# Will this change to a Trainium2 kernel pass its check?

The kernel runs 3 model parts in a row (falcon, hunyuan, whisper) on the 8 cores of one Trainium2 chip. It is written with Tile and Bass and kept as a source tree under src/, which a build step joins into one file. The check builds it, runs it in the instruction-level simulator with the race detector on, and compares the outputs with a reference. The source before the change passes.

## The change

~~~diff
--- a/src/common/ffn.py
+++ b/src/common/ffn.py
@@ -55,4 +55,13 @@
         if us == SENT:
             return
         yield us
+def lagged(gens, lag):
+    waiting = []
+    for gen in gens:
+        yield from until_sent(gen)
+        waiting.append(gen)
+        if len(waiting) > lag:
+            yield from waiting.pop(0)
+    for gen in waiting:
+        yield from gen
 
--- a/src/common/stream.py
+++ b/src/common/stream.py
@@ -42,6 +42,8 @@
             self.tiles[load.name] = tile
     def load(self, tile, src):
         self.env.nc.sync.dma_start(out=tile, in_=src)
+    def small(self, tile, src):
+        self.env.nc.gpsimd.dma_start(out=tile, in_=src)
     def side(self, load, at):
         tile = self.env.tile(load.name, load.shape, BF, at)
         for dst, src in load.parts:
@@ -53,7 +55,7 @@
     def take(self, name):
         assert name in self.tiles, f"{name} has no room yet; ring holds {[e[0] for e in self.live]}"
         return self.tiles[name]
-    def done(self, *names):
+    def done(self, *names, last=None):
         self.live = [e for e in self.live if e[0] not in names]
-        self.pump()
+        self.pump(last)
 
--- a/src/common/vectors.py
+++ b/src/common/vectors.py
@@ -1,38 +1,44 @@
 from src.common.types import BF, F32
-def columns(env, name, entries, span, temp, bank):
-    nc = env.nc
-    counts = [v.shape[0] // w for _, v, w in entries]
-    total = sum(counts)
-    assert total <= 128
-    raw = env.tile(name + "_raw", [total, 128], BF, temp)
-    out = env.tile(name + "_col", [128, total], F32, span)
-    if any(w < 128 for _, _, w in entries):
-        nc.vector.memset(raw[:], 0.0)
-    at, views = 0, {}
-    for (key, v, w), n in zip(entries, counts):
-        env.stream.load(raw[at:at + n, 0:w], v[:].rearrange("(k p) -> k p", p=w))
-        views[key] = out[:, at:at + n]
-        at += n
-    turned = env.bank(name + "_ps", [128, total], BF, bank)
-    nc.tensor.transpose(turned[:], raw[:], env.consts.ident[0:total, 0:total])
-    nc.vector.tensor_copy(out[:], turned[:])
-    return views
+class Columns:
+    def __init__(self, env, name, entries, temp):
+        self.env, self.name, self.entries = env, name, entries
+        self.counts = [v.shape[0] // w for _, v, w in entries]
+        self.total = sum(self.counts)
+        assert self.total <= 128
+        self.raw = env.tile(name + "_raw", [self.total, 128], BF, temp)
+        if any(w < 128 for _, _, w in entries):
+            env.nc.gpsimd.memset(self.raw[:], 0.0)
+        at = 0
+        for (_, v, w), n in zip(entries, self.counts):
+            env.stream.small(self.raw[at:at + n, 0:w], v[:].rearrange("(k p) -> k p", p=w))
+            at += n
+    def turn(self, span, bank):
+        env, nc = self.env, self.env.nc
+        out = env.tile(self.name + "_col", [128, self.total], F32, span)
+        ps = env.bank(self.name + "_ps", [128, self.total], BF, bank)
+        nc.tensor.transpose(ps[:], self.raw[:], env.consts.ident[0:self.total, 0:self.total])
+        nc.vector.tensor_copy(out[:], ps[:])
+        at, views = 0, {}
+        for (key, _, _), n in zip(self.entries, self.counts):
+            views[key] = out[:, at:at + n]
+            at += n
+        return views
 def row(env, name, v, span):
     n = v.shape[0]
     t = env.tile(name, [1, n], BF, span)
-    env.stream.load(t[:], v[:].unsqueeze(0))
+    env.stream.small(t[:], v[:].unsqueeze(0))
     return t
 def rows_of(env, name, vs, span):
     t = env.tile(name, [1, sum(v.shape[0] for v in vs)], BF, span)
     at = 0
     for v in vs:
-        env.stream.load(t[:, at:at + v.shape[0]], v[:].unsqueeze(0))
+        env.stream.small(t[:, at:at + v.shape[0]], v[:].unsqueeze(0))
         at += v.shape[0]
     return t
 def spread(env, name, v, p, span):
     n = v.shape[0]
     t = env.tile(name, [p, n], BF, span)
-    env.stream.load(t[:], v[:].unsqueeze(0).broadcast_to([p, n]))
+    env.stream.small(t[:], v[:].unsqueeze(0).broadcast_to([p, n]))
     return t
 def add_row(env, ps, bias, rows, start=True, stop=False):
     env.nc.tensor.matmul(ps, env.consts.ones[0:1, 0:rows], bias, start=start, stop=stop)
--- a/src/falcon/alibi.py
+++ b/src/falcon/alibi.py
@@ -6,7 +6,7 @@
     g.memset(plan.k[E:E + 2, :, :], 1.0)
     g.memset(plan.q[E:K_AUG, :, :], 0.0)
     slope = env.tile("f_slope", [HEADS, 1], BF, temp)
-    env.stream.load(slope[:], env.ins["falcon_slope"][:].unsqueeze(1))
+    env.stream.small(slope[:], env.ins["falcon_slope"][:].unsqueeze(1))
     pos = env.tile("f_pos", [HEADS, T], F32, temp)
     g.iota(pos[:], pattern=[[1, T]], base=0, channel_multiplier=0, allow_small_or_imprecise_dtypes=True)
     slope_f = env.tile("f_slope_f", [HEADS, 1], F32, temp)
--- a/src/falcon/ffn.py
+++ b/src/falcon/ffn.py
@@ -1,11 +1,11 @@
 from src.common import ffn
-from src.common.ffn import until_sent
+from src.common.ffn import lagged, until_sent
 from src.common.owners import OWN2, REST
 from src.common.types import ALU
 from src.falcon.config import KD, MH, NEXT_M, PIECE
 FIRST = ((0, 3), (3, 3), (6, 3), (9, 2))
 LATER = ((NEXT_M, 3), (NEXT_M + 3, 2))
-SLOT, SENDS, RECVS = 3 * OWN2 * 8 * 2, 4, 3
+SLOT, SENDS, RECVS = 3 * OWN2 * 8 * 2, 4, 4
 def up(env, cols, h, hid, banks):
     for m in range(MH):
         ffn.up(env, lambda k: env.stream.take(f"f_wup{k // 4 * 4}")[:, k % 4, 128 * m:128 * m + 128], KD, h, slice(0, 8), m, hid,
@@ -23,18 +23,13 @@
             self.env.nc.vector.tensor_tensor(self.y[rows, c], ps, self.x1[rows, c], ALU.add)
         return self.sums.run(pieces, m0, count, rows, close, *how)
     def first(self, *how):
-        behind = None
-        for m0, count in FIRST:
-            gen = self.run(self.next, m0, count, slice(0, OWN2), *how)
-            yield from until_sent(gen)
-            if behind:
-                yield from behind
-            behind = gen
+        gens = [self.run(self.next, m0, count, slice(0, OWN2), *how) for m0, count in FIRST]
+        yield from lagged(gens[:-1], 1)
+        yield from until_sent(gens[-1])
         self.env.fill(7.0)
-        yield from behind
+        yield from gens[-1]
     def later(self, *how):
-        for m0, count in LATER:
-            yield from self.run(self.next, m0, count, slice(0, OWN2), *how)
-        for m0 in (0, 8):
-            yield from self.run(self.rest, m0, 8, slice(OWN2, OWN2 + REST), *how)
+        gens = [self.run(self.next, m0, count, slice(0, OWN2), *how) for m0, count in LATER]
+        gens += [self.run(self.rest, m0, 8, slice(OWN2, OWN2 + REST), *how) for m0 in (0, 8)]
+        return lagged(gens, len(gens))
 
--- a/src/falcon/stages.py
+++ b/src/falcon/stages.py
@@ -2,7 +2,7 @@
 from src.common.order import merge, run
 from src.common.owners import BLOCKS, rows_in_order
 from src.common.types import BF, F32
-from src.common.vectors import columns, row, spread
+from src.common.vectors import Columns, row, spread
 from src.falcon import ffn, mix, qkv
 from src.falcon.alibi import constant_rows
 from src.falcon.attend import Attend
@@ -20,9 +20,8 @@
         env, plan, ins = self.env, self.plan, self.env.ins
         span = plan.rest.again()
         n1 = Norm1(env, span)
-        cols = self.cols = columns(env, "f_vec", [
-            ("g_a", ins["falcon_g_a"], 128), ("b_a", ins["falcon_b_a"], 128), ("b_q", ins["falcon_b_q"], 128),
-            ("b_k", ins["falcon_b_k"], 128), ("b_up", ins["falcon_b_up"], 128)], plan.small, span, 7)
+        vec = [(n, ins[f"falcon_{n}"], 128) for n in ("g_a", "b_a", "b_q", "b_k", "b_up")]
+        cols = self.cols = Columns(env, "f_vec", vec, span).turn(plan.small, 7)
         bv = row(env, "f_bv", ins["falcon_b_v"], plan.small)
         xs = [n1.fetch(0)]
         env.stream.pump("f_wq1")
@@ -88,6 +87,7 @@
         self.norm = Norm2(env, self.own, self.x1, self.gain, self.bias, plan.small, plan.rest.start + 4096)
         mix.project(env, self.all_mix, self.b_o, self.norm, (0, 1, 2, 3))
         self.norm.finish()
+        env.fill(6.0)
     def send(self):
         env = self.env
         span = self.plan.rest.again()
@@ -97,10 +97,14 @@
         self.slots = span.again_from()
         self.alls = [env.tile("f_h2all", [128, 8, KD, PIECE], BF, span) for _ in range(4)]
         mine = Span(self.plan.att.start + 12 * 1024, 4096)
-        for q in range(4):
+        self.norm.send(0, self.alls[0], mine, 4)
+        env.stream.hold(self.alls[0][:])
+        env.stream.done(*[f"f_wo1{r}" for r in range(8)], last=f"f_wup{KD - 4}")
+        for q in range(1, 4):
             self.norm.send(q, self.alls[q], mine, 4 + q % 2)
         env.stream.hold(self.alls[3][:])
-        env.stream.done(*[f"f_wo1{r}" for r in range(8)])
+        env.stream.pump()
+        env.fill(8.0)
     def up(self):
         env = self.env
         for h, hid in zip(self.alls, (self.hid_x[:, :, 0:256], self.hid_x[:, :, 256:512], self.hid_y, self.hid_b)):
--- a/src/hunyuan/ffn.py
+++ b/src/hunyuan/ffn.py
@@ -24,19 +24,19 @@
                              bias[:, m:m + 1], banks[(m * groups + g) % len(banks)])
             if last and m % 3 == 2:
                 env.stream.done(f"h_wup{m - 2}")
-    def down(self, bias, chunks, span, banks, sum_banks, stream=None):
+    def down(self, bias, chunks, recvs, span, banks, sum_banks, stream=None):
         env, n = self.env, self.n
-        size, slots = max(c for _, c in chunks) * n * 8 * 2, self.bytes.again() if len(chunks) > 1 else span
-        at = [slots.take(size) for _ in range(4 if len(chunks) > 1 else 2)]
-        half = len(at) // 2
-        sums = ffn.Sums(env, lambda m, c: env.stream.take(f"h_wdn{m // 2 * 2}")[:, m % 2, c], MH, bias, at[:half], at[half:])
+        size, sends = max(c for _, c in chunks) * n * 8 * 2, self.bytes.again() if len(chunks) > 1 else span
+        send_at = [sends.take(size) for _ in chunks]
+        recv_at = [recvs.take(size) for _ in range(recvs.left // size)]
+        sums = ffn.Sums(env, lambda m, c: env.stream.take(f"h_wdn{m // 2 * 2}")[:, m % 2, c], MH, bias, send_at, recv_at)
         temp = env.tile(self.name + "_yt", [n, 512], F32, span)
         def close(ps, c):
             t = temp[:, 0:c.stop - c.start]
             env.nc.vector.tensor_tensor(t, ps, self.gate[0:n, c], ALU.mult)
             env.nc.vector.tensor_tensor(self.y[:, c], t, self.x[0:n, c], ALU.add)
-        for m0, count in chunks:
-            yield from sums.run(self.pieces, m0, count, slice(0, n), close, banks, sum_banks, stream)
+        gens = [sums.run(self.pieces, m0, count, slice(0, n), close, banks, sum_banks, stream) for m0, count in chunks]
+        return gens[0] if len(gens) == 1 else ffn.lagged(gens, len(recv_at))
 ALL_CHUNKS = ((0, D // 128),)
 assert NEXT + MORE == 96 and CHUNKS
 
--- a/src/hunyuan/self_attn.py
+++ b/src/hunyuan/self_attn.py
@@ -3,12 +3,12 @@
 from src.hunyuan.config import E, M_ROW, MINE, OWN, T, TILES
 HALF = T // 2
 class SelfAttention:
-    def __init__(self, env, q, k, v, span):
+    def __init__(self, env, q, k, v, span, exps):
         self.env, self.q, self.k, self.v = env, q, k, v
         self.low, self.inv = ([env.tile(n, [128, TILES], F32, span) for _ in range(MINE)] for n in ("h_low", "h_inv"))
         self.pad = [env.tile("h_pad", [128, TILES, M_ROW + 2], BF, span) for _ in range(MINE)]
         self.rows = env.tile("h_rows", [128, TILES, MINE, E], BF, span)
-        self.p_at = [span.take(TILES * T * 2) for _ in range(2)]
+        self.p_at = [exps.take(TILES * T * 2) for _ in range(2)]
         for t in self.pad:
             env.nc.gpsimd.memset(t[:], 0.0)
     def row_max(self, head, bank_pairs):
--- a/src/hunyuan/stages.py
+++ b/src/hunyuan/stages.py
@@ -5,7 +5,7 @@
 from src.common.owners import BLOCKS, MORE, NEXT, rows_in_order
 from src.common.turn import turn_all
 from src.common.types import ALU, BF, F32
-from src.common.vectors import add_row, columns, row, rows_of
+from src.common.vectors import Columns, add_row, row, rows_of
 from src.hunyuan import cross, cross_kv, modulate, plan, qkv
 from src.hunyuan.config import (BLOCKS3, CHUNKS, D, E, EPS, HEADS, KD, M_ROW, MEM, MH, MINE, N4, OWN, ROOT, SCALE, T,
                                 TILES, V_W)
@@ -21,16 +21,18 @@
         env.stream.side(w_ckv, temp)
         self.text = cross_kv.inputs(env, temp)
         self.cond = modulate.inputs(env, temp)
+        self.vec = (Columns(env, "h_gain", [(n, ins[f"hunyuan_g_{n}"], E) for n in ("qn", "kn", "cqn", "ckn")], self.small),
+                    Columns(env, "h_bup", [("b", ins["hunyuan_b_up"], 128)], self.small))
         env.stream.side(w_mod, self.keep.start)
     def before(self, temp, banks):
-        env, ins, keep = self.env, self.env.ins, self.keep
+        env, keep = self.env, self.keep
         span = temp.sub(6 * 1024)
         temp = temp.sub(temp.left)
-        g = columns(env, "h_gain", [(n, ins[f"hunyuan_g_{n}"], E) for n in ("qn", "kn", "cqn", "ckn")], self.small, span, banks[0])
+        g = self.vec[0].turn(self.small, banks[0])
         for n in g:
             env.nc.vector.tensor_scalar_mul(g[n], g[n], ROOT * (SCALE if "q" in n else 1.0))
         self.gain = {n: v[0:E, :] for n, v in g.items()}
-        self.b_up = columns(env, "h_bup", [("b", ins["hunyuan_b_up"], 128)], self.small, span, banks[0])["b"]
+        self.b_up = self.vec[1].turn(self.small, banks[0])["b"]
         yield 0.1
         every = yield from modulate.compute(env, *self.cond, span, banks)
         self.k_all = env.tile("h_k_all", [E, 8, MINE, MEM], BF, keep)
@@ -49,6 +51,8 @@
     def attention(self, work):
         env, nc = self.env, self.env.nc
         span = work.again()
+        self.late_rows = [row(env, f"h_b{n}", env.ins[f"hunyuan_b_{n}"], span) for n in ("cq", "co", "down")]
+        later = span.at
         q, k = (env.tile(n, [128, MINE, T], BF, span) for n in ("h_q", "h_k"))
         v = env.tile("h_v", [128, TILES, MINE, V_W], BF, span)
         nc.gpsimd.memset(q[64:128, :, :], 0.0)
@@ -59,9 +63,10 @@
         all_mix = [env.tile("h_all_mix", [E, 8, OWN], BF, span) for _ in range(MINE)]
         self.x1 = env.tile("h_x1", [OWN, D], F32, work.end - D * 4)
         self.xb = env.tile("h_xb", [OWN, D], BF, work.end - D * 6)
-        self.work = Span(work.start, work.end - D * 6 - work.start)
-        project = qkv.Project(env, self.h, self.rows[0], (self.gain["qn"], self.gain["kn"]), q, k, v, span)
-        att = SelfAttention(env, q, k, v, span)
+        self.work = Span(later, work.end - D * 6 - later)
+        both = span.sub(2 * TILES * T * 2)
+        project = qkv.Project(env, self.h, self.rows[0], (self.gain["qn"], self.gain["kn"]), q, k, v, both.again())
+        att = SelfAttention(env, q, k, v, span, both.again())
         ps = project.multiply(0, (0, 1, 2, 3), 4)
         for pair in range(qkv.PAIRS):
             n = project.norm(pair, ps)
@@ -107,10 +112,10 @@
             nc.gpsimd.tensor_tensor(self.x1[:, c], temp[:, c], x[:, c], ALU.add)
         env.stream.done(*[f"h_wo{r}" for r in range(8)])
     def cross_attention(self):
-        env, ins, nc = self.env, self.env.ins, self.env.nc
+        env, nc = self.env, self.env.nc
         span = self.work.again()
         span.take(D * 4)
-        b_cq, b_co = (row(env, f"h_b{n}", ins[f"hunyuan_b_{n}"], span) for n in ("cq", "co"))
+        b_cq, b_co, self.b_down = self.late_rows
         x_t, mix_t = (env.tile(n, [128, KD, OWN], BF, span) for n in ("h_xt", "h_mixt"))
         q_t = env.tile("h_cq", [128, HEADS, OWN], BF, span)
         mix = env.tile("h_cmix", [OWN, HEADS, E], BF, span)
@@ -139,7 +144,6 @@
         cross.output(env, mix_t, lambda k: env.stream.take(names[k])[:, 0, :], b_co, names, take, (0, 1, 2))
     def norm3(self, span, temp):
         env, nc = self.env, self.env.nc
-        self.b_down = row(env, "h_bdn", env.ins["hunyuan_b_down"], span)
         self.next_t = env.tile("h_next_t", [128, KD, NEXT], BF, span)
         self.more_t = env.tile("h_more_t", [128, KD, MORE], BF, span)
         self.x_more = env.tile("h_x_more", [MORE, D], F32, span)
@@ -157,26 +161,26 @@
                 c = slice(k, k + 1)
                 env.evac.affine(dst[:, k, :], parts[k // 6][:, k % 6, t0:t0 + n], self.mod[4][:, c], self.mod[3][:, c])
         nc.gpsimd.dma_start(out=self.x_more[:], in_=self.x1[NEXT:OWN, :])
-    def feed_next(self, y, span, more, banks, sum_banks):
-        self.y_next = y
+    def feed_next(self, y, span, more, rest, banks, sum_banks):
+        self.y_next, recvs = y, span.again()
         part = Part(self.env, "h_next", NEXT, self.x1, self.gates[1], y)
         part.gather(self.next_t, span)
-        self.send_more(more)
+        self.send_more(more, rest)
         self.env.fill(5.0)
         run(part.up(self.b_up, 1, span, banks))
-        down = part.down(self.b_down, ALL_CHUNKS, span, banks, sum_banks)
+        down = part.down(self.b_down, ALL_CHUNKS, span.sub(MH * 2 * NEXT * 8 * 2), span, banks, sum_banks)
         run(until_sent(down))
-        self.env.filler.add(self.feed_more(more, (6, 7), (6, 7)))
+        self.env.filler.add(self.feed_more(rest, recvs, (6, 7), (6, 7)))
         self.env.fill(5.0)
         run(down)
-    def send_more(self, span):
-        self.y_more = self.env.tile("h_y_more", [MORE, D], BF, span)
+    def send_more(self, span, rest):
+        self.y_more = self.env.tile("h_y_more", [MORE, D], BF, rest)
         self.more = Part(self.env, "h_more", MORE, self.x_more, self.gates[1], self.y_more)
         self.more.gather(self.more_t, span, "late")
-    def feed_more(self, span, banks, sum_banks):
+    def feed_more(self, span, recvs, banks, sum_banks):
         env = self.env
         yield from self.more.up(self.b_up, 2, span, banks, last=True)
-        yield from self.more.down(self.b_down, CHUNKS, span, banks, sum_banks, "late")
+        yield from self.more.down(self.b_down, CHUNKS, recvs, span, banks, sum_banks, "late")
         env.stream.done(*[f"h_wdn{m}" for m in range(0, MH, 2)])
         self.every = env.nc.dram_tensor("hunyuan_every", [8, OWN, D], BF, addr_space="Shared")
         env.exchange.run([(self.every[:, 0:NEXT, :], self.y_next[:], {"repeat": "R p f -> S R p f"}),
--- a/src/schedule.py
+++ b/src/schedule.py
@@ -41,7 +41,7 @@
         falcon.send()
         falcon.up()
         env.filler.finish()
-        env.filler.add(falcon.down_later((6, 7), (4, 5)))
+        env.filler.add(falcon.down_later((6, 7), (6, 7)))
         falcon.down_first(hand_over.again())
         hunyuan.attention_input(falcon.y[0:OWN, 0:D], Span(work.end - 12 * 1024, 12 * 1024), free.again())
         env.filler.finish()
@@ -49,20 +49,21 @@
         early = Span(falcon.plan.att.end, work.end - 12 * 1024 - falcon.plan.att.end)
         mems = early.sub(7680)
         whisper = Whisper(env, Span(work.start, free.end - work.start - 2560))
-        whisper.fetch(*spots)
-        env.filler.add(whisper.before((mems.start, mems.start + 2560), (mems.start + 5120, free.end - 2560), Span(spots[0] + 6400, 1792), (6, 7)))
+        whisper.fetch(*spots, Span(spots[0] + 6400, 1792))
+        env.filler.add(whisper.before((mems.start, mems.start + 2560), (mems.start + 5120, free.end - 2560), (6, 7)))
         early = Span(mems.end, early.end - mems.end)
         hunyuan.attention(early)
         hunyuan.cross_attention()
-        hunyuan.norm3(hunyuan.work.again(), Span(hunyuan.work.start + 44 * 1024, 6 * 1024))
-        falcon.store()
-        parts = Span(hunyuan.work.start + 11 * 1024, 40 * 1024)
-        hunyuan.feed_next(env.tile("h_y_next", [NEXT, D], BF, hand_over.start), parts.sub(10752), parts, (0, 1, 2), (3, 4, 5))
+        span = hunyuan.work.again()
+        kept = span.sub(7808)
+        parts = span.sub(10752), span.sub(16896), Span(free.end - 2560, mems.end - free.end + 2560)
+        hunyuan.norm3(kept, Span(span.at, 6 * 1024))
+        hunyuan.feed_next(env.tile("h_y_next", [NEXT, D], BF, hand_over.start), *parts, (0, 1, 2), (3, 4, 5))
         x_at = hand_over.start + D * 2
         x = env.tile("w_x", [WT, WD], BF, x_at)
         env.exchange.gather(x[:], hunyuan.y_next[:, 0:WD], "R p f -> S (R p) f")
         env.fill(5.0)
-        whisper.run(x, x_at, Span(hunyuan.keep.start, 8192 + 5760), Span(parts.end, work.end - parts.end))
+        whisper.run(x, x_at, falcon.store, Span(hunyuan.keep.start, 8192 + 5760), Span(span.at, work.end - span.at))
         env.filler.finish()
         hunyuan.store()
 
--- a/src/whisper/ffn.py
+++ b/src/whisper/ffn.py
@@ -6,7 +6,8 @@
     nc = env.nc
     width = MH * 64
     w = env.stream.take("w_wup")
-    hid = env.tile("w_hid", [T, 2 * width], BF, span)
+    hid_at = span.take(4 * width)
+    hid = env.tile("w_hid", [T, 2 * width], BF, hid_at)
     for n in range(2):
         c = slice(width * n, width * n + width)
         ps = env.bank("w_up_ps", [T, width], F32, banks[n])
@@ -16,6 +17,7 @@
         nc.scalar.activation(hid[:, c], ps[:], ACTF.Gelu_apprx_tanh)
     env.stream.done("w_wup")
     env.fill(1.0)
+    later = span.at
     hid_t = env.tile("w_hid_t", [128, MH, T], BF, span)
     turn_all(env, hid_t, hid, T, 128, MH, banks[2:3])
     w = env.stream.take("w_wdn")
@@ -32,8 +34,8 @@
     add_row(env, ps[:], b_down[:], T)
     for r in range(8):
         nc.tensor.matmul(ps[:], env.consts.ident[0:T, 0:T], recv[:, r, :], start=False, stop=r == 7)
-    mine = env.tile("w_sum", [T, SLICE], F32, span)
-    every = env.tile("w_every", [T, 8, SLICE], F32, span)
+    mine = env.tile("w_sum", [T, SLICE], F32, hid_at)
+    every = env.tile("w_every", [T, 8, SLICE], F32, later)
     nc.vector.tensor_copy(mine[:], ps[:])
     env.exchange.gather(every[:], mine[:])
     nc.vector.tensor_tensor(y[:], every[:].rearrange("p s c -> p (s c)"), x[:], ALU.add)
--- a/src/whisper/stages.py
+++ b/src/whisper/stages.py
@@ -1,6 +1,6 @@
 from src.common.norms import norm_turn
 from src.common.types import BF, F32
-from src.common.vectors import columns, row, rows_of
+from src.common.vectors import Columns, row, rows_of
 from src.whisper import cross, cross_kv, ffn, plan, self_attn, wide
 from src.whisper.config import D, E, EPS, G, HEADS, K_AUG, KD, MEM, R_TILES, SCALE, T, V_W
 class Whisper:
@@ -8,22 +8,23 @@
         self.env, self.keep = env, keep
         self.k_t = env.tile("w_ck_t", [128, HEADS, MEM], BF, keep)
         self.v = env.tile("w_cv", [128, R_TILES, HEADS, V_W], BF, keep)
-    def fetch(self, k_at, v_at):
-        for load, at in zip(plan.loads_before(self.env.ins), (k_at, v_at)):
-            self.env.stream.side(load, at)
-    def before(self, mem_at, mem_t_at, temp, banks):
+    def fetch(self, k_at, v_at, temp):
         env, ins = self.env, self.env.ins
+        for load, at in zip(plan.loads_before(ins), (k_at, v_at)):
+            env.stream.side(load, at)
         vec = [(n, ins[f"whisper_{n}"], 128) for n in ("g_a", "b_a", "g_c", "b_c", "g_m", "b_m")]
-        self.cols = columns(env, "w_vec", vec, self.keep, temp, banks[0])
-        cb = env.ins["whisper_b_ck"]
+        cb = ins["whisper_b_ck"]
+        self.vec = [Columns(env, "w_vec", vec, temp), Columns(env, "w_bck2", [("b", cb[0:256], 128)], temp),
+                    Columns(env, "w_bck1", [("b", cb[256:G], 64)], temp)]
+        self.b_cv = row(env, "w_bcv", ins["whisper_b_cv"], temp)
+    def before(self, mem_at, mem_t_at, banks):
+        env = self.env
+        self.cols, two, one = (v.turn(self.keep, banks[0]) for v in self.vec)
         b_ck = env.tile("w_bck", [128, 3], F32, self.keep)
-        two = columns(env, "w_bck2", [("b", cb[0:256], 128)], self.keep, temp, banks[0])["b"]
-        one = columns(env, "w_bck1", [("b", cb[256:G], 64)], self.keep, temp, banks[0])["b"]
-        env.nc.vector.tensor_copy(b_ck[:, 0:2], two)
-        env.nc.vector.tensor_copy(b_ck[:, 2:3], one)
-        b_cv = row(env, "w_bcv", ins["whisper_b_cv"], temp)
-        yield from cross_kv.run(env, b_cv, b_ck[:], self.k_t, self.v, mem_at, mem_t_at, banks)
-    def run(self, x, y_at, keep, span):
+        env.nc.vector.tensor_copy(b_ck[:, 0:2], two["b"])
+        env.nc.vector.tensor_copy(b_ck[:, 2:3], one["b"])
+        yield from cross_kv.run(env, self.b_cv, b_ck[:], self.k_t, self.v, mem_at, mem_t_at, banks)
+    def run(self, x, y_at, quiet, keep, span):
         env, ins, nc, cols = self.env, self.env.ins, self.env.nc, self.cols
         x1 = env.tile("w_x1", [T, D], F32, keep)
         b_cq, b_up, b_down = (row(env, f"w_b{n}", ins[f"whisper_b_{n}"], keep) for n in ("cq", "up", "down"))
@@ -56,6 +57,7 @@
         env.fill(1.0)
         self_attn.to_rows(env, q_t, ps[0], SCALE, t, 4)
         env.fill(1.0)
+        quiet()
         cross.attend(env, q_t, self.k_t, self.v, mix, t, 1, 4, (0, 4), 5)
         t = temp.again()
         every = wide.gather_mix(env, mix, t, 4)
~~~

## Review

The change moves small loads to another queue, lags the sums and relocates many tiles. What does src/schedule.py set as the spans and the order of the stages?

~~~text
$ cat -n src/schedule.py | sed -n '1,75p'
1	from src.common.arena import Arena, Span
2	from src.common.consts import Consts
3	from src.common.env import Env
4	from src.common.evac import Evac
5	from src.common.exchange import Exchange
6	from src.common.order import Fill
7	from src.common.owners import NEXT
8	from src.common.stream import Stream
9	from src.common.types import BF, ENG
10	from src.falcon import plan as falcon_plan
11	from src.falcon.stages import Falcon
12	from src.hunyuan import plan as hunyuan_plan
13	from src.hunyuan.config import D, OWN
14	from src.hunyuan.stages import Hunyuan
15	from src.whisper import plan as whisper_plan
16	from src.whisper.config import D as WD, T as WT
17	from src.whisper.stages import Whisper
18	SBUF = 212736
19	CONST, HAND, KEEP, RING = 2560, 5632, 27 * 1024, 60 * 1024
20	def run(tc, ins, outs):
21	    pools = tc.sbuf_pool(name="sbuf", bufs=1), tc.psum_pool(name="psum", bufs=1)
22	    with pools[0] as sbuf, pools[1] as psum, tc.manual_schedule(engines={ENG.SP, ENG.PE}):
23	        env = Env(tc, ins, outs, Arena(sbuf, psum))
24	        span = Span(0, SBUF, "sbuf")
25	        env.consts = Consts(env, span.sub(CONST, "constants"))
26	        env.exchange, env.evac = Exchange(env), Evac(env)
27	        env.stream = Stream(env, span.sub(RING, "ring"))
28	        hand_over = span.sub(HAND, "hand-over")
29	        keep = span.sub(KEEP, "what does not depend on the layer before")
30	        work = span.sub(span.left, "work")
31	        env.stream.plan(falcon_plan.qkv_loads(ins) + falcon_plan.out_loads(ins))
32	        env.stream.plan(falcon_plan.ffn_loads(ins) + hunyuan_plan.loads(ins))
33	        env.stream.plan(whisper_plan.loads(ins))
34	        env.filler = Fill()
35	        falcon, hunyuan = Falcon(env, work.again()), Hunyuan(env, keep)
36	        falcon.projections()
37	        falcon.attention(hunyuan.fetch)
38	        free = Span(falcon.plan.att.start, 16896)
39	        env.filler.add(hunyuan.before(free.again(), (6, 7)))
40	        falcon.output()
41	        falcon.send()
42	        falcon.up()
43	        env.filler.finish()
44	        env.filler.add(falcon.down_later((6, 7), (4, 5)))
45	        falcon.down_first(hand_over.again())
46	        hunyuan.attention_input(falcon.y[0:OWN, 0:D], Span(work.end - 12 * 1024, 12 * 1024), free.again())
47	        env.filler.finish()
48	        spots = falcon.plan.att.end - 8 * 1024, work.end - 8 * 1024
49	        early = Span(falcon.plan.att.end, work.end - 12 * 1024 - falcon.plan.att.end)
50	        mems = early.sub(7680)
51	        whisper = Whisper(env, Span(work.start, free.end - work.start - 2560))
52	        whisper.fetch(*spots)
53	        env.filler.add(whisper.before((mems.start, mems.start + 2560), (mems.start + 5120, free.end - 2560), Span(spots[0] + 6400, 1792), (6, 7)))
54	        early = Span(mems.end, early.end - mems.end)
55	        hunyuan.attention(early)
56	        hunyuan.cross_attention()
57	        hunyuan.norm3(hunyuan.work.again(), Span(hunyuan.work.start + 44 * 1024, 6 * 1024))
58	        falcon.store()
59	        parts = Span(hunyuan.work.start + 11 * 1024, 40 * 1024)
60	        hunyuan.feed_next(env.tile("h_y_next", [NEXT, D], BF, hand_over.start), parts.sub(10752), parts, (0, 1, 2), (3, 4, 5))
61	        x_at = hand_over.start + D * 2
62	        x = env.tile("w_x", [WT, WD], BF, x_at)
63	        env.exchange.gather(x[:], hunyuan.y_next[:, 0:WD], "R p f -> S (R p) f")
64	        env.fill(5.0)
65	        whisper.run(x, x_at, Span(hunyuan.keep.start, 8192 + 5760), Span(parts.end, work.end - parts.end))
66	        env.filler.finish()
67	        hunyuan.store()
~~~

The schedule takes some spans with sub and builds others, such as free and parts, from hand-computed offsets; it runs SP and PE in manual order. How does src/common/ffn.py order the send and receive buffers and the sums?

~~~text
$ cat -n src/common/ffn.py | sed -n '1,60p'
1	from src.common.order import pe_us
2	from src.common.types import ACTF, BF, F32
3	from src.common.vectors import add_row
4	SENT = 0.0
5	def up(env, weight, kd, h, cores, m, hid, bias, bank):
6	    nc, t = env.nc, h.shape[3]
7	    n = cores.stop - cores.start
8	    ps = env.bank("up_ps", [128, n, t], F32, bank)
9	    for k in range(kd):
10	        nc.tensor.matmul(ps[:], weight(k), h[:, cores, k, :], start=k == 0, stop=k == kd - 1)
11	    nc.scalar.activation(hid[:, m, :], ps[:].rearrange("p r t -> p (r t)"), ACTF.Gelu_apprx_tanh, bias=bias)
12	    return pe_us(kd * n * t)
13	def down(env, weight, mh, hid, bank):
14	    ps = env.bank("dn_ps", [128, hid.shape[2]], F32, bank)
15	    for m in range(mh):
16	        env.nc.tensor.matmul(ps[:], weight(m), hid[:, m, :], start=m == 0, stop=m == mh - 1)
17	    return ps
18	def swap(env, recv, send, stream=None):
19	    flat = "p r j t -> p r (j t)"
20	    env.exchange.all_to_all(recv[:].rearrange(flat), send[:].rearrange(flat), stream=stream)
21	def total(env, recv, bias, rows, bank):
22	    nc, count, n = env.nc, recv.shape[2], rows.stop - rows.start
23	    ps = env.bank("sum_ps", [128, 128 * count], F32, bank)
24	    add_row(env, ps[rows, :], bias, n)
25	    for j in range(count):
26	        for r in range(8):
27	            nc.tensor.matmul(ps[rows, 128 * j:128 * j + 128], recv[:, r, j, :], env.consts.ident[:],
28	                             start=False, stop=j == count - 1 and r == 7)
29	    return ps[rows, :]
30	class Sums:
31	    def __init__(self, env, weight, mh, bias, send_at, recv_at):
32	        self.env, self.weight, self.mh, self.bias = env, weight, mh, bias
33	        self.send_at, self.recv_at, self.n = send_at, recv_at, 0
34	    def run(self, pieces, m0, count, rows, close, banks, sum_banks, stream=None):
35	        env, t, n = self.env, rows.stop - rows.start, 0
36	        send = env.tile("send", [128, 8, count, t], BF, self.send_at[self.n % len(self.send_at)])
37	        recv = env.tile("recv", [128, 8, count, t], BF, self.recv_at[self.n % len(self.recv_at)])
38	        self.n += 1
39	        for j in range(count):
40	            c = slice(128 * (m0 + j), 128 * (m0 + j) + 128)
41	            for hid, place, view in pieces:
42	                ps = down(env, lambda m: self.weight(m, c), self.mh, hid, banks[n % len(banks)])
43	                n += 1
44	                env.evac.copy(place(send, j), view(ps[:]))
45	                yield pe_us(self.mh * hid.shape[2])
46	        swap(env, recv, send, stream)
47	        yield SENT
48	        for j in range(0, count, 4):
49	            k = min(4, count - j)
50	            c = slice(128 * (m0 + j), 128 * (m0 + j + k))
51	            close(total(env, recv[:, :, j:j + k, :], self.bias[:, c], rows, sum_banks[(j // 4) % len(sum_banks)]), c)
52	            yield pe_us(8 * k * 128)
53	def until_sent(gen):
54	    for us in gen:
55	        if us == SENT:
56	            return
57	        yield us
~~~

The schedule leaves the exchange protocol open. How does src/common/exchange.py count sends and receipts?

~~~text
$ cat -n src/common/exchange.py | sed -n '1,80p'
1	from concourse.replica_groups import get_hbm_peer
2	from src.common.types import ENG, GROUPS
3	SLOTS = 128
4	class Exchange:
5	    def __init__(self, env):
6	        self.env, self.tc = env, env.tc
7	    def run(self, moves, stream=None):
8	        outs = [m[0] for m in moves]
9	        with self.tc.collective(replica_groups=GROUPS, shared_outs=outs, sems=1, stream=stream) as cc:
10	            total = 0
11	            for out, in_, how in moves:
12	                total += cc.remote_dma_broadcast_einops(out, in_, remote_sem=cc.sems[0], **how)
13	            cc.wait_inc(cc.sems[0], total, acquire=outs)
14	    def gather(self, out, in_, pattern="R p f -> S p R f", stream=None):
15	        self.run([(out, in_, {"repeat": pattern})], stream)
16	    def all_to_all(self, out, in_, pattern="R p S f -> S p R f", stream=None):
17	        self.run([(out, in_, {"rearrange": pattern})], stream)
18	    def swap_pair(self, moves, stream=None):
19	        outs = [out for out, _ in moves]
20	        with self.tc.collective(replica_groups=GROUPS, shared_outs=outs, sems=1, stream=stream) as cc:
21	            engines = set()
22	            for arm in self.tc.SwitchCoreId([ENG.Pool], n=SLOTS):
23	                peer = get_hbm_peer(arm.pa)
24	                for out, in_ in moves:
25	                    cc.remote_dma(out, in_, remote_sem=cc.sems[0], pid=peer.peer_pid, routing_id=peer.peer_routing_id,
26	                                  dma_engine_mask=peer.peer_dma_mask)
27	                engines.add(peer.peer_dma_mask.bit_count())
28	            cc.wait_inc(cc.sems[0], engines.pop() * len(moves), acquire=outs)
29	            assert not engines
~~~

Sums.run picks send and receive addresses by self.n when each generator starts; Exchange.run gives its total to cc.wait_inc on cc.sems[0], with the outputs in acquire=. How does src/hunyuan/stages.py place its tiles in the spans of before and attention?

~~~text
$ cat -n src/hunyuan/stages.py | sed -n '1,80p'
1	from src.common.arena import Span
2	from src.common.ffn import until_sent
3	from src.common.norms import inv_sqrt, norm_turn, normalize
4	from src.common.order import merge, run
5	from src.common.owners import BLOCKS, MORE, NEXT, rows_in_order
6	from src.common.turn import turn_all
7	from src.common.types import ALU, BF, F32
8	from src.common.vectors import add_row, columns, row, rows_of
9	from src.hunyuan import cross, cross_kv, modulate, plan, qkv
10	from src.hunyuan.config import (BLOCKS3, CHUNKS, D, E, EPS, HEADS, KD, M_ROW, MEM, MH, MINE, N4, OWN, ROOT, SCALE, T,
11	                                TILES, V_W)
12	from src.hunyuan.ffn import ALL_CHUNKS, Part
13	from src.hunyuan.self_attn import SelfAttention
14	class Hunyuan:
15	    def __init__(self, env, keep):
16	        self.env, self.small = env, keep.sub(1024)
17	        self.keep = keep.sub(keep.left)
18	    def fetch(self, temp):
19	        env, ins = self.env, self.env.ins
20	        w_mod, w_ckv = plan.loads_before(ins)
21	        env.stream.side(w_ckv, temp)
22	        self.text = cross_kv.inputs(env, temp)
23	        self.cond = modulate.inputs(env, temp)
24	        env.stream.side(w_mod, self.keep.start)
25	    def before(self, temp, banks):
26	        env, ins, keep = self.env, self.env.ins, self.keep
27	        span = temp.sub(6 * 1024)
28	        temp = temp.sub(temp.left)
29	        g = columns(env, "h_gain", [(n, ins[f"hunyuan_g_{n}"], E) for n in ("qn", "kn", "cqn", "ckn")], self.small, span, banks[0])
30	        for n in g:
31	            env.nc.vector.tensor_scalar_mul(g[n], g[n], ROOT * (SCALE if "q" in n else 1.0))
32	        self.gain = {n: v[0:E, :] for n, v in g.items()}
33	        self.b_up = columns(env, "h_bup", [("b", ins["hunyuan_b_up"], 128)], self.small, span, banks[0])["b"]
34	        yield 0.1
35	        every = yield from modulate.compute(env, *self.cond, span, banks)
36	        self.k_all = env.tile("h_k_all", [E, 8, MINE, MEM], BF, keep)
37	        self.v_all = env.tile("h_v_all", [128, 8, 2, MINE, V_W], BF, keep)
38	        yield from cross_kv.run(env, *self.text, self.gain["ckn"], self.k_all, self.v_all, temp.again(), banks)
39	        self.mod, self.gates = modulate.fetch(env, every, keep, span, banks[0])
40	    def attention_input(self, x, temp, span):
41	        env, ins = self.env, self.env.ins
42	        self.x = x
43	        self.rows = rows_of(env, "h_bqkv", [ins[f"hunyuan_b_{n}"] for n in "qkv"], temp), row(env, "h_bo", ins["hunyuan_b_o"], temp)
44	        mine = env.tile("h_ht", [128, KD, OWN], BF, temp)
45	        self.h = env.tile("h_hall", [128, KD, T], BF, span)
46	        norm_turn(env, mine, x, EPS, self.mod[1], self.mod[0], temp, "h_n1", (0, 1), 6.0)
47	        env.exchange.gather(self.h[:].rearrange("p k (r t) -> p k r t", t=OWN), mine[:], "R p k t -> S p k R t")
48	        env.stream.hold(self.h[:])
49	    def attention(self, work):
50	        env, nc = self.env, self.env.nc
51	        span = work.again()
52	        q, k = (env.tile(n, [128, MINE, T], BF, span) for n in ("h_q", "h_k"))
53	        v = env.tile("h_v", [128, TILES, MINE, V_W], BF, span)
54	        nc.gpsimd.memset(q[64:128, :, :], 0.0)
55	        nc.gpsimd.memset(k[64:128, :, :], 0.0)
56	        nc.gpsimd.memset(k[M_ROW:M_ROW + 2, :, :], 1.0)
57	        nc.gpsimd.memset(v[:, :, :, E:V_W], 1.0)
58	        mixes = [env.tile("h_mix", [E, 8, OWN], BF, span) for _ in range(MINE)]
59	        all_mix = [env.tile("h_all_mix", [E, 8, OWN], BF, span) for _ in range(MINE)]
60	        self.x1 = env.tile("h_x1", [OWN, D], F32, work.end - D * 4)
61	        self.xb = env.tile("h_xb", [OWN, D], BF, work.end - D * 6)
62	        self.work = Span(work.start, work.end - D * 6 - work.start)
63	        project = qkv.Project(env, self.h, self.rows[0], (self.gain["qn"], self.gain["kn"]), q, k, v, span)
64	        att = SelfAttention(env, q, k, v, span)
65	        ps = project.multiply(0, (0, 1, 2, 3), 4)
66	        for pair in range(qkv.PAIRS):
67	            n = project.norm(pair, ps)
68	            if pair + 1 < qkv.PAIRS:
69	                ps = project.multiply(pair + 1, (0, 1, 2, 3), 4)
70	            else:
71	                env.stream.done("h_wqkv")
72	                env.fill(3.0)
73	            project.turn(pair, n, (5, 6))
74	        def close(head):
75	            run(att.pending)
76	            att.turn(head, mixes[head][:], 6)
77	            env.exchange.all_to_all(all_mix[head][:], mixes[head][:])
78	        run(att.row_max(0, (0, 2)))
79	        env.fill(2.0)
80	        att.max_rows(0, 6)
~~~

In lagged, a generator is sent before the oldest is popped, so lag plus one receipts are outstanding. The new Part.down uses len(recv_at) as lag. What does src/hunyuan/ffn.py set as self.bytes and self.pieces?

~~~text
$ cat -n src/hunyuan/ffn.py | sed -n '1,45p'
1	from src.common import ffn
2	from src.common.owners import MORE, NEXT
3	from src.common.types import ALU, BF, F32
4	from src.hunyuan.config import CHUNKS, D, KD, MH
5	class Part:
6	    def __init__(self, env, name, n, x, gate, y):
7	        self.env, self.name, self.n, self.x, self.gate, self.y = env, name, n, x, gate, y
8	    def gather(self, mine, span, stream=None):
9	        env = self.env
10	        self.bytes = span.sub(9 * KD * self.n * 2)
11	        self.h = env.tile(self.name + "_hall", [128, 8, KD, self.n], BF, self.bytes.start)
12	        env.exchange.gather(self.h[:].rearrange("p r k t -> p r (k t)"), mine[:].rearrange("p k t -> p (k t)"), stream=stream)
13	    def up(self, bias, groups, span, banks, last=False):
14	        env, n = self.env, 8 // groups
15	        self.hid = env.tile(self.name + "_hid", [128, MH, 8 * self.n], BF, span)
16	        cores = [slice(n * g, n * g + n) for g in range(groups)]
17	        hids = [self.hid[:, :, c.start * self.n:c.stop * self.n] for c in cores]
18	        self.pieces = [(hid, lambda send, j, c=c: send[:, c, j, :], lambda ps: ps.rearrange("p (r t) -> p r t", t=self.n))
19	                       for c, hid in zip(cores, hids)]
20	        for m in range(MH):
21	            w = env.stream.take(f"h_wup{m // 3 * 3}")
22	            for g in range(groups):
23	                yield ffn.up(env, lambda k: w[:, k, 128 * (m % 3):128 * (m % 3) + 128], KD, self.h, cores[g], m, hids[g],
24	                             bias[:, m:m + 1], banks[(m * groups + g) % len(banks)])
25	            if last and m % 3 == 2:
26	                env.stream.done(f"h_wup{m - 2}")
27	    def down(self, bias, chunks, span, banks, sum_banks, stream=None):
28	        env, n = self.env, self.n
29	        size, slots = max(c for _, c in chunks) * n * 8 * 2, self.bytes.again() if len(chunks) > 1 else span
30	        at = [slots.take(size) for _ in range(4 if len(chunks) > 1 else 2)]
31	        half = len(at) // 2
32	        sums = ffn.Sums(env, lambda m, c: env.stream.take(f"h_wdn{m // 2 * 2}")[:, m % 2, c], MH, bias, at[:half], at[half:])
33	        temp = env.tile(self.name + "_yt", [n, 512], F32, span)
34	        def close(ps, c):
35	            t = temp[:, 0:c.stop - c.start]
36	            env.nc.vector.tensor_tensor(t, ps, self.gate[0:n, c], ALU.mult)
37	            env.nc.vector.tensor_tensor(self.y[:, c], t, self.x[0:n, c], ALU.add)
38	        for m0, count in chunks:
39	            yield from sums.run(self.pieces, m0, count, slice(0, n), close, banks, sum_banks, stream)
40	ALL_CHUNKS = ((0, D // 128),)
41	assert NEXT + MORE == 96 and CHUNKS
~~~

The slot counts depend on constants that have not been read. Which values do CHUNKS, MORE, NEXT, MH, KD and the like have?

~~~text
$ grep -rnE '^[A-Z][A-Z0-9_, ]* = ' src
src/hunyuan/config.py:2:T, D, HID = 768, 1408, 6144
src/hunyuan/config.py:3:OWN, TILES = OWN2, 6
src/hunyuan/config.py:4:HEADS, E = 16, 88
src/hunyuan/config.py:5:MINE = 2
src/hunyuan/config.py:6:KD, MH = D // 128, HID // 8 // 128
src/hunyuan/config.py:7:MEM, MEM_D = 256, 1024
src/hunyuan/config.py:8:KM = MEM_D // 128
src/hunyuan/config.py:9:EPS = 1e-6
src/hunyuan/config.py:10:SCALE = 0.106600358
src/hunyuan/config.py:11:ROOT = float(E) ** 0.5
src/hunyuan/config.py:12:N4 = D // 4
src/hunyuan/config.py:13:BLOCKS3 = ((0, 512), (512, 512), (1024, 384))
src/hunyuan/config.py:14:CHUNKS = ((0, 3), (3, 3), (6, 3), (9, 2))
src/hunyuan/config.py:15:M_ROW = 96
src/hunyuan/config.py:16:V_W = E + 2
src/hunyuan/modulate.py:4:WIDTH = 6 * D // 8
src/hunyuan/modulate.py:5:PART = WIDTH // 3
src/hunyuan/plan.py:4:SPEC = {
src/hunyuan/self_attn.py:4:HALF = T // 2
src/hunyuan/ffn.py:40:ALL_CHUNKS = ((0, D // 128),)
src/hunyuan/qkv.py:6:QK = 2 * MINE * E
src/hunyuan/qkv.py:7:PAIRS = 3
src/whisper/config.py:1:T, D, HID = 96, 1280, 5120
src/whisper/config.py:2:HEADS, E = 5, 64
src/whisper/config.py:3:G = HEADS * E
src/whisper/config.py:4:KD, MH = D // 128, HID // 8 // 128
src/whisper/config.py:5:MEM = 1536
src/whisper/config.py:6:R_TILES = MEM // 128
src/whisper/config.py:7:HALF = MEM // 2
src/whisper/config.py:8:EPS = 1e-5
src/whisper/config.py:9:SCALE = 0.125
src/whisper/config.py:10:N4 = D // 4
src/whisper/config.py:11:CHUNKS = ((0, 128), (128, 128), (256, 64))
src/whisper/config.py:12:K_AUG = 66
src/whisper/config.py:13:V_W = E + 2
src/whisper/config.py:14:SLICE = D // 8
src/whisper/plan.py:4:SPEC = {
src/schedule.py:18:SBUF = 212736
src/schedule.py:19:CONST, HAND, KEEP, RING = 2560, 5632, 27 * 1024, 60 * 1024
src/common/owners.py:1:NEXT, MORE, REST = 12, 84, 32
(79 lines in all)
~~~

The generators depend on the fill budgets. How do src/common/order.py's Fill, run and merge spend the microseconds?

~~~text
$ cat -n src/common/order.py | sed -n '1,70p'
1	from collections import deque
2	def run(gen):
3	    for _ in gen:
4	        pass
5	def merge(main, other, ahead=0):
6	    gens = [other] * ahead + [main]
7	    for g in gens:
8	        next(g, None)
9	    live = [main, other]
10	    while live:
11	        for g in list(live):
12	            if next(g, live) is live:
13	                live.remove(g)
14	class Fill:
15	    def __init__(self):
16	        self.queue = deque()
17	    def add(self, gen):
18	        self.queue.append(gen)
19	    def fill(self, us):
20	        while self.queue and us > 0:
21	            took = next(self.queue[0], None)
22	            if took is None:
23	                self.queue.popleft()
24	            else:
25	                us -= took
26	    def finish(self, count=None):
27	        for _ in range(len(self.queue) if count is None else count):
28	            run(self.queue.popleft())
29	def pe_us(columns, matmuls=0):
30	    return columns / 1950.0 + 0.003 * matmuls
~~~

MORE is 84, so size is 3*84*8*2 = 4032 and recvs of 10752 bytes yields 2 slots for 4 chunks; lagged with lag 2 allocates chunk 2 over slot 0 before chunk 0 is read. Which page says what a new tile does to an overlapping one?

~~~text
$ grep -rnE 'overlap|release|offset=|keepalive' docs
(library or docs, not printed)
~~~

The grep pointed to docs/trainium-docs/programming-models/02-tile.md lines 29 to 61 for tile offsets. What does that section say of a newer tile written over an older one?

~~~text
$ cat -n docs/trainium-docs/programming-models/02-tile.md | sed -n '44,85p'
(library or docs, not printed)
~~~

The Tile page says that Tile adds the waits for tiles placed with offset=: such a tile is not first written before earlier-written tiles on the same bytes have been used for the last time. The lagged receives are then likely safe if trace order allows. Open: the new fill(6.0) may run hunyuan.before, whose free span covers mine. How much time and which bytes of span does src/hunyuan/modulate.py take in hunyuan.before?

~~~text
$ cat -n src/hunyuan/modulate.py | sed -n '1,70p'
1	from src.common.types import ACTF, ALU, BF, F32
2	from src.common.vectors import add_row, row
3	from src.hunyuan.config import D, KD, OWN
4	WIDTH = 6 * D // 8
5	PART = WIDTH // 3
6	def inputs(env, temp):
7	    cond = env.tile("h_cond", [KD, 128], BF, temp)
8	    env.stream.load(cond[:], env.ins["hunyuan_cond"][0, :].rearrange("(k p) -> k p", p=128))
9	    return cond, row(env, "h_bmod", env.ins["hunyuan_b_mod"], temp)
10	def compute(env, cond, bias, temp, banks):
11	    nc = env.nc
12	    ps = env.bank("h_cond_ps", [128, KD], BF, banks[0])
13	    nc.tensor.transpose(ps[:], cond[:], env.consts.ident[0:KD, 0:KD])
14	    c = env.tile("h_cond_col", [128, KD], F32, temp)
15	    th = env.tile("h_tanh", [128, KD], F32, temp)
16	    s = env.tile("h_silu", [128, KD], BF, temp)
17	    nc.vector.tensor_copy(c[:], ps[:])
18	    nc.scalar.activation(th[:], c[:], ACTF.Tanh, scale=0.5)
19	    nc.vector.scalar_tensor_tensor(th[:], th[:], 1.0, c[:], ALU.add, ALU.mult)
20	    nc.vector.tensor_scalar_mul(s[:], th[:], 0.5)
21	    out = env.tile("h_mod_row", [1, WIDTH], F32, temp)
22	    w = env.stream.take("h_wmod")
23	    for n in range(3):
24	        c = slice(PART * n, PART * n + PART)
25	        ps = env.bank("h_mod_ps", [1, PART], F32, banks[n % len(banks)])
26	        add_row(env, ps[:], bias[:, c], 1)
27	        for k in range(KD):
28	            nc.tensor.matmul(ps[:], s[:, k:k + 1], w[:, k, c], start=False, stop=k == KD - 1)
29	        env.evac.copy(out[:, c], ps[:])
30	        yield 2.2
31	    mine = nc.dram_tensor("h_mod_mine", [WIDTH], F32)
32	    every = nc.dram_tensor("h_mod_all", [6 * D], F32)
33	    nc.gpsimd.dma_start(out=mine[:].unsqueeze(0), in_=out[:])
34	    env.exchange.gather(every[:], mine[:], "R e -> S (R e)", "side")
35	    return every
36	def fetch(env, every, span, temp, bank):
37	    nc = env.nc
38	    raw = env.tile("h_mod_raw", [6 * KD, 128], F32, temp)
39	    nc.sync.dma_start(out=raw[:], in_=every[:].rearrange("(k p) -> k p", p=128))
40	    cols = env.tile("h_mod_col", [128, 6 * KD], F32, span)
41	    ps = env.bank("h_mod_turn", [128, 6 * KD], F32, bank)
42	    nc.tensor.transpose(ps[:], raw[:], env.consts.ident32[0:6 * KD, 0:6 * KD])
43	    nc.vector.tensor_copy(cols[:], ps[:])
44	    for j in (1, 4):
45	        nc.vector.tensor_scalar_add(cols[:, KD * j:KD * j + KD], cols[:, KD * j:KD * j + KD], 1.0)
46	    gates = []
47	    for j in (2, 5):
48	        g = env.tile(f"h_gate{j}", [OWN, D], F32, span)
49	        nc.sync.dma_start(out=g[:], in_=every[D * j:D * j + D].unsqueeze(0).broadcast_to([OWN, D]))
50	        gates.append(g)
51	    part = {j: cols[:, KD * j:KD * j + KD] for j in range(6)}
52	    return part, gates
~~~

Which tiles does src/hunyuan/cross_kv.py put into the temp part from free.start + 6144 on, and across which yields do they live?

~~~text
$ cat -n src/hunyuan/cross_kv.py | sed -n '1,70p'
1	from src.common.norms import head_norm
2	from src.common.turn import turn_all
3	from src.common.types import BF, F32
4	from src.common.vectors import add_row, rows_of
5	from src.hunyuan.config import E, EPS, KM, MEM, MEM_D, MINE, V_W
6	def inputs(env, temp):
7	    mem = env.tile("h_mem", [128, 2, MEM_D], BF, temp)
8	    env.stream.load(mem[:], env.ins["hunyuan_mem"][:, :].rearrange("(j p) c -> p j c", p=128))
9	    return mem, rows_of(env, "h_bckv", [env.ins["hunyuan_b_ck"], env.ins["hunyuan_b_cv"]], temp)
10	def run(env, mem, bias, gain, k_all, v_all, temp, banks):
11	    nc = env.nc
12	    mem_t = env.tile("h_mem_t", [128, 2, KM, 128], BF, temp)
13	    k_mine = env.tile("h_k_mine", [E, MINE, MEM], BF, temp)
14	    v_mine = env.tile("h_v_mine", [128, 2, MINE, V_W], BF, temp)
15	    nc.vector.memset(v_mine[:], 1.0)
16	    w = env.stream.take("h_wckv")
17	    for j in range(2):
18	        part = temp.again_from()
19	        turn_all(env, mem_t[:, j, :, :], mem[:, j, :], 128, 128, KM, banks[:1])
20	        yield 0.6
21	        ps = env.bank("h_ckv_ps", [128, 2 * MINE * E], F32, banks[1])
22	        add_row(env, ps[:], bias[:], 128)
23	        for k in range(KM):
24	            nc.tensor.matmul(ps[:], mem_t[:, j, k, :], w[:, k, :], start=False, stop=k == KM - 1)
25	        yield 1.5
26	        kn = env.tile("h_kn", [128, MINE, E], BF, part)
27	        head_norm(env, kn[:], [ps[:, 0:MINE * E]], MINE, E, EPS, part, "h_ck")
28	        env.evac.copy(v_mine[:, j, :, 0:E], ps[:, MINE * E:].rearrange("p (h e) -> p h e", h=MINE))
29	        yield 0.0
30	        turn_all(env, k_mine[:, :, 128 * j:128 * j + 128], kn[:].rearrange("p h e -> p (h e)"), 128, E, MINE, banks[:1], scale=gain)
31	    env.exchange.gather(k_all[:].rearrange("p r h t -> p r (h t)"), k_mine[:].rearrange("p h t -> p (h t)"), stream="side")
32	    env.exchange.gather(v_all[:].rearrange("p r j h e -> p r (j h e)"), v_mine[:].rearrange("p j h e -> p (j h e)"), stream="side")
~~~

hunyuan.before yields 0.1 and three times 2.2 for fill(6.0), and stops before h_mem_t; fill(8.0) covers 4.2 after the sends. Still open is chunk 2's receive over chunk 0's unread one. What does the Tile page say beyond line 85 on other cores' writes?

~~~text
$ cat -n docs/trainium-docs/programming-models/02-tile.md | sed -n '85,118p'
(library or docs, not printed)
~~~

In its section on pool reuse waits, the page counts other cores' writes into a tile among the users that Tile does not see, and asks that the signal allowing them list the tile, in its release= or in the collective's shared_outs=; src/common/exchange.py uses shared_outs. What wait_inc does stays open. The largest risk is the third Hunyuan receive over the first. Does the check accept it?

## Verdict

1. The change lags the sums, moves small loads to gpsimd and relocates tiles. Before, each Hunyuan chunk was summed before the next was sent.
2. Largest risk: recvs holds 10752 // 4032 = 2 slots for 4 chunks, and lagged sends chunk 2 before it sums chunk 0. By the Tile page, the first write of a tile with offset= waits for the last use of those written earlier on its bytes; exchange.run lists the tile in shared_outs. Chunk 0's sum on PE follows directly and needs its own earlier exchange, so likely no cycle arises. What wait_inc does was not read.
3. fill(6.0) takes 0.1 + 3*2.2, so h_mem_t comes after the sends, and mine at 12288 lies beyond the first 6144 bytes.
4. Open: head_norm sizes, and src/hunyuan/cross.py.

Forecast: passes.

## The check

~~~text
tile_stack_falcon_hunyuan_whisper.py: 45 modules, 1803 lines
Relative error of output 0 in the simulator: 4.642e-03
Relative error of output 1 in the simulator: 5.015e-03
Relative error of output 2 in the simulator: 6.546e-03
1 passed
~~~

## What the pass rests on

The check passed with three relative errors below 0.7 percent, so the reused Hunyuan receive slot held. A pass does not show why. Does the safety rest on summing the oldest chunk first, ahead of the sum of the chunk that takes over its slot?

lagged in src/common/ffn.py finishes the oldest waiting generator. Hunyuan chunk 2 receives in slot 0 while chunk 0 is unread, so its ready signal waits for chunk 0's sum, which PE, in written order, must reach before chunk 2's sum. With waiting.pop() the newest goes first: chunk 2's sum stands on PE ahead of chunk 0's, yet needs data that cannot arrive until chunk 0's sum frees the slot. The scheduler should find a cycle. Falcon's four receive slots should be untouched.

~~~diff
--- a/src/common/ffn.py
+++ b/src/common/ffn.py
@@ -61,7 +61,7 @@
         yield from until_sent(gen)
         waiting.append(gen)
         if len(waiting) > lag:
-            yield from waiting.pop(0)
+            yield from waiting.pop()
     for gen in waiting:
         yield from gen
 
~~~

Likely a deadlock: Tile's scheduler should refuse the kernel at the build, with PE at the add or sum matmuls of src/common/ffn.py's total for Hunyuan chunk 2, and the tile recv waiting for the release of the older recv.

~~~text
tile_stack_falcon_hunyuan_whisper.py: 45 modules, 1803 lines
E   concourse.bass_interp.DeadlockException: Deadlock detected!
E   Tile w_mix_t_7268 (needed by I-7271, InstMemset from src/whisper/wide.py:10) is waiting for a slot of tag 'offset=191232 bytes=576 bufs=1 align_bytes=32' of pool 'sbuf' (bufs=1); live tiles on the bytes of that tag's free slots: w_cq_6953.
E   Tile w_wup_7368 (needed by I-7369, InstDMACopy from src/common/stream.py:44) is waiting for a slot of tag 'offset=23552 bytes=12800 bufs=1 align_bytes=32' of pool 'sbuf' (bufs=1); live tiles on the bytes of that tag's free slots: w_wco01_6785, w_wco02_6791, w_wco10_6797, w_wco11_6803.
E   Tile recv_6988 (needed by I-7078, InstRemoteDMABroadcastHostgenTriggerAnt from src/common/exchange.py:9) is waiting for a slot of tag 'offset=156544 bytes=4032 bufs=1 align_bytes=32' of pool 'sbuf' (bufs=1); all of that tag's slots are held by recv_6732.
E   If the tiles on a line above must be live at the same time, raise bufs= for their tag or give some of them another tag.
E   If tiles on the same bytes must be live at the same time, give one of them other bytes, for example with offset= or a larger ring window.
Core 0 deadlocked waiting for tile slot w_mix_t_7268 (space=SB, bytes=73728, tag=Some("offset=191232 bytes=576 bufs=1 align_bytes=32_sbuf_95")) in I-7271
Core 0 deadlocked waiting for tile slot w_wup_7368 (space=SB, bytes=1638400, tag=Some("offset=23552 bytes=12800 bufs=1 align_bytes=32_sbuf_95")) in I-7369
Core 0 deadlocked waiting for tile slot recv_6988 (space=SB, bytes=516096, tag=Some("offset=156544 bytes=4032 bufs=1 align_bytes=32_sbuf_95")) in I-7078
(cores stuck: [0]; every core's waits and its program are in check.log)
1 failed
~~~

## Why

In src/hunyuan/ffn.py the lag is the number of receive slots, 10752 // 4032 = 2, so chunk 2's exchange is written while chunk 0's recv, on the same bytes, is unread. With waiting.pop(0), lagged in src/common/ffn.py writes chunk 0's sum next on PE, ahead of chunk 2's, and the check passed. With waiting.pop(), the only edit between the two runs, the build deadlocked: a 4032-byte recv, needed by a trigger from src/common/exchange.py:9, waited for a slot held by an older recv. The message does not name PE's instruction, and the runs do not isolate the change's other moves. For Hunyuan's chunks, the versions that passed wrote the older recv's sum on PE ahead of the sum of the recv that took its slot; with that order reversed, the build failed.

Read before the verdict: src/schedule.py:1-75, src/common/ffn.py:1-60, src/common/exchange.py:1-80, src/hunyuan/stages.py:1-80, src/hunyuan/ffn.py:1-45, src/common/order.py:1-70, docs/trainium-docs/programming-models/02-tile.md:44-85, src/hunyuan/modulate.py:1-70, src/hunyuan/cross_kv.py:1-70, docs/trainium-docs/programming-models/02-tile.md:85-118.
